# Will this change to a Trainium2 kernel pass its check?

The kernel runs 3 model parts in a row (fnetb, mingru, cerebras) on the 8 cores of one Trainium2 chip. It is written with Tile and Bass and kept as a source tree under src/, which a build step joins into one file. The check builds it, runs it in the instruction-level simulator with the race detector on, and compares the outputs with a reference. The source before the change passes.

## The change

~~~diff
--- a/src/cerebras/mix.py
+++ b/src/cerebras/mix.py
@@ -3,10 +3,10 @@
 from src.cerebras.spread import SLOTS, weight_left
 from src.common.env import ACT, ALU, P
 from src.common.turns import turn_blocks
-def weighted_sum(env, head, bank):
-    values, spread = env.get("values", "spread_p")
+def weighted_sum(env, head):
+    values, spread = env.get("values"), env.get("spread_p")[head]
     quads = SLOTS[head] // 4
-    ps = env.arena.bank("mix", bank, [P])
+    ps = env.arena.bank("mix", head, [P])
     for q in range(quads):
         for j in range(4):
             for group in range(4):
@@ -14,18 +14,16 @@
                 env.nc.tensor.matmul(ps[group * 32 : (group + 1) * 32, :], weight_left(spread, head, group, q, j),
                                      values[quad // QUADS][:, quad % QUADS, j, :], start=q == 0 and j == 0,
                                      stop=q == quads - 1 and j == 3)
-    return ps
+    env.live.setdefault("sums", {})[head] = ps
 def mix(env):
     nc, take = env.nc, env.arena.take
-    v, new, inverse = env.get("v", "new_weights", "inverse")
+    v, new, inverse, sums = env.get("v", "new_weights", "inverse", "sums")
     out, turned, every = take("cerebras.mix"), take("cerebras.mix_turned"), take("cerebras.all_mix")
     parity = env.consts.parity(nc.vector)
     with env.exchange.open(every[:]) as port:
         for head in range(2):
-            ps = weighted_sum(env, head, 2 + head)
-            nc.vector.scalar_tensor_tensor(v[:, head, :], v[:, head, :], new[head][:], ps[:], ALU.mult, ALU.add)
-            nc.scalar.activation(out[:, head, :], v[:, head, :], ACT.Copy, scale=inverse[head][:])
-        for head in range(2):
+            nc.vector.scalar_tensor_tensor(v[:, head, :], v[:, head, :], new[head][:], sums[head][:], ALU.mult, ALU.add)
+            nc.vector.tensor_scalar(out[:, head, :], v[:, head, :], inverse[head][:], None, ALU.mult)
             t = turn_blocks(env, 6 + head, [out[:, head, :]])
             if head == 0:
                 nc.vector.tensor_copy(turned[:, bass.ds(parity * 64, P)], t[:, 0, :])
--- a/src/cerebras/norms.py
+++ b/src/cerebras/norms.py
@@ -23,7 +23,7 @@
     x = env.get("all_x2")[:].rearrange("p r n -> p (r n)")
     normed, h = take("cerebras.normed_m"), take("cerebras.h_m")
     cols = [slice(i * 384, (i + 1) * 384) for i in range(4)]
-    moments, rstd = mean_and_rstd(env, [x[:, c] for c in cols], EPS)
+    moments, rstd = mean_and_rstd(env, [x[:, c] for c in cols], EPS, mark="x2")
     center(env, [normed[:, c] for c in cols], [x[:, c] for c in cols], moments, rstd)
     turn_out(env, normed[:], [h[:, m, :] for m in range(BLOCKS)], 0, "cerebras_g_m", "cerebras_b_m")
     env.put(cerebras_h_m=h)
--- a/src/cerebras/out_proj.py
+++ b/src/cerebras/out_proj.py
@@ -12,7 +12,7 @@
         accumulate(env, ps[:], [(heads[:, h * P : (h + 1) * P], w_o[:, h, :]) for h in range(HEADS)])
         add_rows(env, ps[:], env.consts.row("cerebras_b_o"))
         own = x[:, bass.ds((env.consts.number(nc.vector) % 4) * COLS, COLS)]
-        nc.vector.tensor_tensor(short[:], ps[:], own, ALU.add)
+        env.marks.set("mix", nc.vector.tensor_tensor(short[:], ps[:], own, ALU.add))
         port.all_gather(short[:])
         nc.vector.tensor_tensor(x2[:], ps[:], own, ALU.add)
         nc.gpsimd.tensor_tensor(x2[:], x2[:], env.get("bias_down")[:], ALU.add)
--- a/src/cerebras/plan.py
+++ b/src/cerebras/plan.py
@@ -13,7 +13,8 @@
     "w_up": ("wa", 18432, [4, CORE_HIDDEN], BF16, BLOCKS // 4),
     "w_down": ("wa", 0, [2, WIDTH], BF16, HIDDEN_BLOCKS // 2),
     "spread_q": ("wb", 0, [6144], BF16),
-    "spread_p": ("wb", 12288, [6144], BF16),
+    "spread_p0": ("wb", 12288, [4096], BF16),
+    "spread_p1": ("wb", 20480, [2048], BF16),
     "w_o": ("wb", 24576, [BLOCKS, COLS], BF16),
     "head_bias": ("const", 6144, [2, 2], F32),
     "head_rows": ("const", 6176, [2, 128], BF16),
@@ -24,7 +25,7 @@
     "v": ("act", 4096, [2, 128], F32),
     "scratch": ("act", 5120, [128], F32),
     "h": ("act", 6144, [2, BLOCKS, 128], BF16),
-    "weights": ("act", 12288, [2, 4, 4, 32], BF16),
+    "weights": ("act", 12288, [4, 4, 32], BF16, 2),
     "mix": ("act", 14336, [2, 128], BF16),
     "mix_turned": ("act", 14848, [COLS], BF16),
     "all_mix": ("act", 15360, [8, COLS], BF16),
--- a/src/cerebras/scores.py
+++ b/src/cerebras/scores.py
@@ -1,26 +1,23 @@
 from src.cerebras.spread import SLOTS, left, spread_query_view
 from src.common.env import ALU, P
 def clear_spread(env):
-    spread_q, spread_p = env.arena.take("cerebras.spread_q"), env.arena.take("cerebras.spread_p")
-    env.nc.vector.memset(spread_q[:], 0.0)
-    env.nc.vector.memset(spread_p[:], 0.0)
+    spread_q, spread_p = env.arena.take("cerebras.spread_q"), [env.arena.take(f"cerebras.spread_p{i}") for i in range(2)]
+    for tile in (spread_q, *spread_p):
+        env.nc.vector.memset(tile[:], 0.0)
     env.put(spread_q=spread_q, spread_p=spread_p)
 def spread_query(env):
     q, spread = env.get("q", "spread_q")
     for head in range(2):
         own = q[:, head, :].rearrange("p (g c) -> p g c", g=4)[:, :, : SLOTS[head]]
         env.nc.vector.tensor_copy(spread_query_view(spread, head), own)
-def scores(env):
+def scores(env, head):
     keys, spread = env.get("keys", "spread_q")
-    out = []
-    for head in range(2):
-        ps = env.arena.bank("scores", 2 + head, [P])
-        for slot in range(SLOTS[head]):
-            for group in range(4):
-                env.nc.tensor.matmul(ps[group * 32 : (group + 1) * 32, :], left(spread, head, group, slot),
-                                     keys[head][:, group * SLOTS[head] + slot, :], start=slot == 0, stop=slot == SLOTS[head] - 1)
-        out.append(ps)
-    env.put(scores=out)
+    ps = env.arena.bank("scores", 2 + head, [P])
+    for slot in range(SLOTS[head]):
+        for group in range(4):
+            env.nc.tensor.matmul(ps[group * 32 : (group + 1) * 32, :], left(spread, head, group, slot),
+                                 keys[head][:, group * SLOTS[head] + slot, :], start=slot == 0, stop=slot == SLOTS[head] - 1)
+    env.live.setdefault("scores", {})[head] = ps
 def new_scores(env):
     nc = env.nc
     q, k = env.get("q", "k")
@@ -29,7 +26,7 @@
     for head in range(2):
         ps = env.arena.bank("new", 6 + head, [P])
         nc.tensor.matmul(ps[:], q[:, head, :], k[:, head, :], start=True, stop=True)
-        score = env.arena.small("new_score", [1])
+        score = env.arena.small(f"new_score_{head}", [1])
         nc.vector.scalar_tensor_tensor(scratch[:], ps[:], 1.0, env.consts.ident32[:], ALU.mult, ALU.mult, accum_out=score[:])
         out.append(score)
     env.put(new_scores=out)
--- a/src/cerebras/softmax.py
+++ b/src/cerebras/softmax.py
@@ -1,32 +1,30 @@
 from src.cerebras.spread import SLOTS, spread_weight_view
 from src.common.env import ACT, ALU, BF16, P
-def softmax(env):
-    nc, small = env.nc, env.arena.small
-    scores, new = env.get("scores", "new_scores")
-    weights = env.arena.take("cerebras.weights")
-    new_weights, inverse = [], []
-    for head in range(2):
-        peak, fresh, total = small("peak", [1]), small("fresh", [1]), small("total", [1])
-        nc.vector.reduce_max(peak[:], scores[head][:], axis=env.axis_x)
-        nc.vector.tensor_scalar(peak[:], peak[:], new[head][:], -1.0, ALU.max, ALU.mult)
-        fourfold = scores[head][:].rearrange("p (i j) -> p j i", j=4).unsqueeze(2).broadcast_to([P, 4, 4, 32])
-        nc.scalar.activation(weights[:, head], fourfold, ACT.Exp, bias=peak[:], accum_out=total[:])
-        nc.scalar.activation(fresh[:], new[head][:], ACT.Exp, bias=peak[:])
-        nc.vector.scalar_tensor_tensor(total[:], total[:], 0.25, fresh[:], ALU.mult, ALU.add)
-        nc.vector.reciprocal(total[:], total[:])
-        new_weights.append(fresh)
-        inverse.append(total)
-    env.put(weights=weights, new_weights=new_weights, inverse=inverse)
-def spread_weights(env):
+def softmax(env, head):
     nc = env.nc
-    weights, spread = env.get("weights", "spread_p")
-    for head in range(2):
-        turned = env.arena.bank("weights", 4 + head, [4, P], BF16)
-        for j in range(4):
-            nc.tensor.transpose(turned[:, j, :], weights[:, head, j].rearrange("p d i -> p (d i)"), env.consts.ident[:])
-        n = SLOTS[head]
-        for s in range(4):
-            own = turned[s * 32 : (s + 1) * 32].rearrange("p j (g c) -> p g c j", g=4)[:, :, s:n:4, :]
-            out = spread_weight_view(spread, head, s)
-            nc.vector.tensor_copy(out, own) if s % 2 else nc.scalar.activation(out, own, ACT.Copy)
+    small = lambda name: env.arena.small(f"{name}_{head}", [1])
+    scores, new = env.get("scores")[head], env.get("new_scores")[head]
+    if head == 0:
+        env.put(weights=[env.arena.take("cerebras.weights", i) for i in range(2)], new_weights={}, inverse={})
+    weights = env.get("weights")[head]
+    peak, fresh, total = small("peak"), small("fresh"), small("total")
+    nc.vector.reduce_max(peak[:], scores[:], axis=env.axis_x)
+    nc.vector.tensor_scalar(peak[:], peak[:], new[:], -1.0, ALU.max, ALU.mult)
+    fourfold = scores[:].rearrange("p (i j) -> p j i", j=4).unsqueeze(2).broadcast_to([P, 4, 4, 32])
+    nc.scalar.activation(weights[:], fourfold, ACT.Exp, bias=peak[:], accum_out=total[:])
+    nc.scalar.activation(fresh[:], new[:], ACT.Exp, bias=peak[:])
+    nc.vector.scalar_tensor_tensor(total[:], total[:], 0.25, fresh[:], ALU.mult, ALU.add)
+    nc.vector.reciprocal(total[:], total[:])
+    env.get("new_weights")[head] = fresh
+    env.get("inverse")[head] = total
+def spread_weights(env, head):
+    nc = env.nc
+    weights, spread = env.get("weights")[head], env.get("spread_p")[head]
+    turned = env.arena.bank("weights", 4 + head, [4, P], BF16)
+    for j in range(4):
+        nc.tensor.transpose(turned[:, j, :], weights[:, j].rearrange("p d i -> p (d i)"), env.consts.ident[:])
+    for s in range(4):
+        own = turned[s * 32 : (s + 1) * 32].rearrange("p j (g c) -> p g c j", g=4)[:, :, s : SLOTS[head] : 4, :]
+        out = spread_weight_view(spread, head, s)
+        nc.scalar.activation(out, own, ACT.Copy) if head else nc.vector.tensor_copy(out, own)
 
--- a/src/cerebras/spread.py
+++ b/src/cerebras/spread.py
@@ -10,10 +10,10 @@
     return tile[:, at : at + 32]
 def spread_weight_view(tile, head, s):
     quads = SLOTS[head] // 4
-    first = tile[s * 32 : (s + 1) * 32, START[head] + s : START[head] + s + 1]
+    first = tile[s * 32 : (s + 1) * 32, s : s + 1]
     partitions = list(first.ap)[0]
     return bass.AP(first.tensor, first.offset, [list(partitions), [quads * 128, 4], [132, quads], [32, 4]])
 def weight_left(tile, head, group, quad, j):
-    at = START[head] + ((group * (SLOTS[head] // 4) + quad) * 4 + j) * 32
+    at = ((group * (SLOTS[head] // 4) + quad) * 4 + j) * 32
     return tile[:, at : at + 32]
 
--- a/src/common/consts.py
+++ b/src/common/consts.py
@@ -2,14 +2,15 @@
 from concourse import bass
 from concourse.masks import make_identity
 from src.common.env import BF16, CORES, F32, P
-from src.common.vectors import COLUMNS, EARLY_ROWS, ROWS, count, load_vectors
+from src.common.vectors import COLUMNS, EARLY_ROWS, FIRST_COLUMNS, ROWS, count, load_vectors
 BEFORE, NOT_BEFORE, ODD, EVEN = 0, 3, 6, 7
 PLAN = {
     "ident": ("const", 0, [P], BF16),
     "ident32": ("const", 256, [P], F32),
     "ones": ("const", 768, [P], BF16),
     "place_row": ("const", 1024, [9], F32),
-    "columns": ("const", 1088, [count(COLUMNS)], F32),
+    "columns_a": ("const", 1088, [count(COLUMNS[:FIRST_COLUMNS])], F32),
+    "columns_b": ("const", 1152, [count(COLUMNS[FIRST_COLUMNS:])], F32),
     "rows": ("const", 1536, [sum(n for _, n in ROWS)], BF16),
     "minus_half": ("const", 7520, [1], F32),
     "place_short": ("const", 7552, [9], BF16),
@@ -40,9 +41,9 @@
         self.load_place()
         self.vectors = load_vectors(env, nc.scalar)
     def column(self, name, block=0, n=1):
-        first, size = self.vectors.where[name]
+        columns, first, size = self.vectors.where[name]
         assert block + n <= size
-        return self.vectors.columns[:, first + block : first + block + n]
+        return columns[:, first + block : first + block + n]
     def row(self, name, first=0, n=None):
         rows, start, size = self.vectors.where[name]
         n = size - first if n is None else n
--- /dev/null
+++ b/src/common/tables.py
@@ -0,0 +1,4 @@
+def load_table(env, function):
+    spot = env.arena.small("table", [1])
+    env.nc.scalar.activation(spot[:], env.consts.ident32[:, 0:1], function)
+
--- a/src/common/turns.py
+++ b/src/common/turns.py
@@ -9,17 +9,15 @@
 def turn_out(env, row, outs, bank, gain, bias=None):
     nc, column = env.nc, env.consts.column
     blocks = len(outs)
-    half = (blocks + 1) // 2
-    for start in (0, half):
-        part = range(start, min(start + half, blocks))
-        turned = turn_blocks(env, bank + start // half, [row[:, every(blocks, m)] for m in part])
-        for m in part:
-            scale, shift = column(gain, m), column(bias, m) if bias else None
-            source = turned[:, m - start, :]
-            if m % 2:
-                nc.scalar.activation(outs[m], source, ACT.Identity, bias=shift if bias else 0.0, scale=scale)
-            elif bias:
-                nc.vector.tensor_scalar(outs[m], source, scale, shift, ALU.mult, ALU.add)
-            else:
-                nc.vector.tensor_scalar(outs[m], source, scale, None, ALU.mult)
+    turned = [env.arena.bank("turn", bank + i, [(blocks + 1) // 2, P], BF16) for i in range(2)]
+    for m, out in enumerate(outs):
+        source = turned[m % 2][:, m // 2, :]
+        nc.tensor.transpose(source, row[:, every(blocks, m)], env.consts.ident[:])
+        scale, shift = column(gain, m), column(bias, m) if bias else None
+        if m % 2:
+            nc.scalar.activation(out, source, ACT.Identity, bias=shift if bias else 0.0, scale=scale)
+        elif bias:
+            nc.vector.tensor_scalar(out, source, scale, shift, ALU.mult, ALU.add)
+        else:
+            nc.vector.tensor_scalar(out, source, scale, None, ALU.mult)
 
--- a/src/common/vectors.py
+++ b/src/common/vectors.py
@@ -1,5 +1,5 @@
 from types import SimpleNamespace
-from src.common.env import BF16, P
+from src.common.env import ACT, BF16, P
 from src.common.products import every
 COLUMNS = (
     ("fnetb_g_a0", 6), ("fnetb_b_a0", 6), ("fnetb_b_m0up", 12),
@@ -12,6 +12,7 @@
 )
 HEADS = ("cerebras_b_q", "cerebras_b_k")
 EARLY_ROWS = (("fnetb_g_b0", 768), ("fnetb_b_b0", 768))
+FIRST_COLUMNS = 2
 def count(columns):
     return sum(n for _, n in columns)
 def load_vectors(env, engine):
@@ -31,19 +32,20 @@
     with env.tc.tile_critical(done={(sem, 16 * len(loads)): [tile[:] for tile in (*tiles, heads)]}):
         for out, in_ in loads:
             engine.dma_start(out=out, in_=in_).then_inc(sem, 16)
-    return SimpleNamespace(where=where, heads=heads, columns=None)
-def spread_columns(env, bank):
+    return SimpleNamespace(where=where, heads=heads)
+def spread_columns(env, bank, first, last):
     nc, v = env.nc, env.consts.vectors
-    ps = env.arena.bank("columns", bank, [count(COLUMNS)])
+    total = count(COLUMNS[first:last])
+    ps = env.arena.bank("columns", bank, [total])
+    tile = env.arena.take("const.columns_a" if first == 0 else "const.columns_b")
     at = 0
-    for name, n in COLUMNS:
-        row, start, size = v.where[name]
-        v.where[name] = (at, n)
+    for name, n in COLUMNS[first:last]:
+        row, begin, size = v.where[name]
         for k in range(n):
-            nc.tensor.matmul(ps[:, at + k : at + k + 1], row[:, start:][:, every(n, k, 0, size)], env.consts.ones[:, :1], start=True, stop=True)
+            nc.tensor.matmul(ps[:, at + k : at + k + 1], row[:, begin:][:, every(n, k, 0, size)], env.consts.ones[:, :1], start=True, stop=True)
+        v.where[name] = (tile, at, n)
         at += n
-    v.columns = env.arena.take("const.columns")
-    nc.vector.tensor_copy(v.columns[:], ps[:])
+    nc.vector.tensor_copy(tile[:], ps[:])
 def turn_heads(env, bank):
     turned = env.arena.bank("heads", bank, [2, 3], dtype=BF16)
     env.nc.tensor.transpose(turned[:].rearrange("p v h -> p (v h)"), env.consts.vectors.heads[:], env.consts.ident[:6, :6])
@@ -55,5 +57,5 @@
     for first in range(0, n, step):
         ps = env.arena.bank("spread_row", bank, [step])
         nc.tensor.matmul(ps[:], env.consts.ones[:], env.consts.row(name, first, step), start=True, stop=True)
-        nc.vector.tensor_copy(out[:, first : first + step], ps[:])
+        nc.scalar.activation(out[:, first : first + step], ps[:], ACT.Copy)
 
--- a/src/fnetb/block.py
+++ b/src/fnetb/block.py
@@ -9,7 +9,9 @@
     for i, (f, slots) in enumerate(own_first(HIDDEN_BLOCKS, OWN_FIRST)):
         ps = env.arena.bank("up", i % 4, [slots.stop - slots.start, P])
         accumulate(env, ps[:], [(w_up[k][:, every(HIDDEN_BLOCKS, f)], x1[:, slots, k * P : (k + 1) * P]) for k in range(BLOCKS)])
-        nc.scalar.activation(hidden[:, f, slots, :], ps[:], ACT.Gelu_apprx_tanh, bias=c.column("fnetb_b_m0up", f))
+        done = nc.scalar.activation(hidden[:, f, slots, :], ps[:], ACT.Gelu_apprx_tanh, bias=c.column("fnetb_b_m0up", f))
+        if i == OWN_FIRST:
+            env.marks.set("x1", done)
     env.put(hidden=hidden)
 def down(env):
     x1, hidden, w_down = env.get("x1", "hidden", "fnetb_w_down")
--- a/src/fnetb/loads.py
+++ b/src/fnetb/loads.py
@@ -17,7 +17,7 @@
     env.put(fnetb_w_down=env.stream.rows("fnetb.w_down", "fnetb_w_m0down"))
 def spread_rows(env):
     gain, bias = env.arena.take("fnetb.gain"), env.arena.take("fnetb.bias")
-    spread_row(env, "fnetb_g_b0", gain, 6)
-    spread_row(env, "fnetb_b_b0", bias, 7)
+    spread_row(env, "fnetb_g_b0", gain, 0)
+    spread_row(env, "fnetb_b_b0", bias, 1)
     env.put(fnetb_gain=gain, fnetb_bias=bias)
 
--- a/src/mingru/block.py
+++ b/src/mingru/block.py
@@ -13,7 +13,9 @@
             accumulate(env, ps[-1][:], [(w[k][:, every(HIDDEN_BLOCKS, f)], h[:, slots, k * P : (k + 1) * P]) for k in range(BLOCKS)])
         out = hidden[:, f, slots, :]
         nc.scalar.activation(out, ps[0][:], ACT.Silu)
-        nc.vector.tensor_tensor(out, ps[1][:], out, ALU.mult)
+        gated = nc.vector.tensor_tensor(out, ps[1][:], out, ALU.mult)
+        if i == OWN_FIRST:
+            env.marks.set("h_m", gated)
     env.put(hidden=hidden)
 def down(env):
     x1, hidden, w_down = env.get("mingru_x1", "hidden", "mingru_w_down")
--- a/src/mingru/recurrence.py
+++ b/src/mingru/recurrence.py
@@ -27,7 +27,9 @@
             nc.scalar.activation(k, gate[:, 0, :], ACT.Tanh, bias=bias[:, c : c + 1], scale=0.5)
             nc.gpsimd.tensor_scalar(f, k, -0.5, 0.5, ALU.mult, ALU.add)
             nc.gpsimd.tensor_scalar(k, k, 0.5, 0.5, ALU.mult, ALU.add)
-            nc.vector.scalar_tensor_tensor(f, update[:, 0, :], consts.column("mingru_b_u", c), f, ALU.add, ALU.mult)
+            gated = nc.vector.scalar_tensor_tensor(f, update[:, 0, :], consts.column("mingru_b_u", c), f, ALU.add, ALU.mult)
+            if (slot, c) == (OTHER, 0):
+                env.marks.set("h", gated)
             if before:
                 scans(*before)
             before = (c, slot)
--- a/src/schedule.py
+++ b/src/schedule.py
@@ -3,13 +3,15 @@
 from src.cerebras import norms as cerebras_norms
 from src.cerebras.cache import load_keys, load_values, turn_keys
 from src.cerebras.hand_over import hand_over
-from src.cerebras.mix import mix
+from src.cerebras.mix import mix, weighted_sum
 from src.cerebras.out_proj import out_proj as cerebras_out
 from src.cerebras.qkv import key, query, value
 from src.cerebras.scores import clear_spread, new_scores, scores, spread_query
 from src.cerebras.softmax import softmax, spread_weights
+from src.common.env import ACT
 from src.common.outputs import store_columns, store_tokens
-from src.common.vectors import spread_columns
+from src.common.tables import load_table
+from src.common.vectors import COLUMNS, FIRST_COLUMNS, spread_columns
 from src.fnetb import block as fnetb_block
 from src.fnetb import loads as fnetb_loads
 from src.fnetb.norm_a import norm_a
@@ -29,74 +31,89 @@
     return lambda env: load_values(env, range(first, last))
 def hold(mark):
     return lambda env: env.stream.hold(mark)
+def table(function):
+    return lambda env: load_table(env, function)
 STAGES = (
     ("f.load", fnetb_loads.load_transform),
     ("short", lambda env: env.stream.shorten()),
     ("f.load", fnetb_loads.load_up),
+    ("f.turn", turn_time),
+    ("f.mix_time", mix_time),
+    ("f.columns", lambda env: spread_columns(env, 7, 0, FIRST_COLUMNS)),
+    ("f.mix_width", mix_width),
+    ("f.rows", fnetb_loads.spread_rows),
+    ("f.norm_a", norm_a),
+    ("f.columns", lambda env: spread_columns(env, 7, FIRST_COLUMNS, len(COLUMNS))),
+    ("table", table(ACT.Gelu_apprx_tanh)),
+    ("f.up", fnetb_block.up),
+    ("hold", hold("x1")),
     ("f.load", fnetb_loads.load_down),
     ("m.load", mingru_loads.load_gates),
-    ("f.turn", turn_time),
-    ("f.mix_time", mix_time),
-    ("f.mix_width", mix_width),
-    ("f.columns", lambda env: spread_columns(env, 7)),
-    ("c.load", keys_in(0, 4)),
-    ("m.load", mingru_loads.load_side_and_out),
-    ("c.load", keys_in(4, 7)),
-    ("f.norm_a", norm_a),
-    ("f.rows", fnetb_loads.spread_rows),
+    ("f.down", fnetb_block.down),
     ("c.bias", cerebras_loads.pick_biases),
     ("m.place", lambda env: env.consts.spread_place(7)),
-    ("f.up", fnetb_block.up),
-    ("f.down", fnetb_block.down),
-    ("c.keys", keys_turned(0, "aaaaaa")),
     ("f.norm_b", norm_b),
-    ("m.load", mingru_loads.load_gate_up),
-    ("m.load", mingru_loads.load_down),
+    ("hold", hold("f.sums")),
+    ("m.load", mingru_loads.load_side_and_out),
+    ("c.load", keys_in(0, 2)),
+    ("table", table(ACT.Silu)),
     ("m.norm_a", mingru_norms.norm_a),
     ("m.scans", local_scans),
+    ("hold", hold("h")),
+    ("c.load", keys_in(2, 7)),
+    ("m.load", mingru_loads.load_gate_up),
     ("m.share_ends", share_ends),
     ("m.side", side_branch),
     ("m.weigh", weigh_scans),
-    ("c.keys", keys_turned(6, "aaaa")),
+    ("c.keys", keys_turned(0, "aaaaaa")),
     ("m.start", start_states),
-    ("hold", hold("ends")),
-    ("c.load", keys_in(7, 8)),
-    ("c.load", cerebras_loads.load_q),
     ("m.finish", finish_scans),
     ("m.out", out_proj),
     ("hold", hold("m.sums")),
+    ("m.load", mingru_loads.load_down),
+    ("c.keys", keys_turned(6, "aaaaa")),
+    ("m.norm_m", mingru_norms.norm_m),
+    ("m.gate_up", mingru_block.gate_up),
+    ("hold", hold("h_m")),
+    ("c.load", keys_in(7, 10)),
+    ("c.load", cerebras_loads.load_q),
     ("c.load", cerebras_loads.load_kv),
-    ("c.keys", keys_turned(10, "aaaaa")),
-    ("m.norm_m", mingru_norms.norm_m),
-    ("c.load", keys_in(8, 12)),
-    ("c.load", values_in(0, 3)),
-    ("f.store", lambda env: store_tokens(env, 0, env.get("y0")[:])),
-    ("m.gate_up", mingru_block.gate_up),
     ("c.clear", clear_spread),
     ("m.down", mingru_block.down),
     ("c.clear", cerebras_norms.clear_slots),
     ("c.hand_over", hand_over),
-    ("c.keys", keys_turned(15, "adadadada")),
+    ("c.keys", keys_turned(11, "adadad")),
+    ("hold", hold("y1")),
+    ("c.load", keys_in(10, 12)),
+    ("c.keys", keys_turned(17, "adadada")),
     ("c.norm_a", cerebras_norms.norm_a),
     ("hold", hold("x")),
-    ("c.load", values_in(3, 9)),
+    ("c.load", values_in(0, 12)),
     ("c.load", cerebras_loads.load_out),
-    ("c.load", values_in(9, 12)),
-    ("c.load", cerebras_loads.load_up),
     ("c.bias", cerebras_loads.spread_bias_down),
     ("c.query", query),
     ("c.query", spread_query),
-    ("c.scores", scores),
     ("c.key", key),
     ("c.new", new_scores),
+    ("table", table(ACT.Exp)),
+    ("c.scores", lambda env: scores(env, 0)),
+    ("c.scores", lambda env: scores(env, 1)),
+    ("c.softmax", lambda env: softmax(env, 0)),
     ("c.value", value),
+    ("c.softmax", lambda env: softmax(env, 1)),
+    ("c.weights", lambda env: spread_weights(env, 0)),
+    ("c.weights", lambda env: spread_weights(env, 1)),
+    ("table", table(ACT.Gelu_apprx_tanh)),
+    ("c.mix", lambda env: weighted_sum(env, 0)),
+    ("c.mix", lambda env: weighted_sum(env, 1)),
+    ("c.mix", mix),
+    ("f.store", lambda env: store_tokens(env, 0, env.get("y0")[:])),
+    ("c.out", cerebras_out),
+    ("hold", hold("mix")),
+    ("c.load", cerebras_loads.load_up),
     ("c.load", cerebras_loads.load_down),
-    ("c.softmax", softmax),
-    ("c.weights", spread_weights),
-    ("c.mix", mix),
-    ("c.out", cerebras_out),
+    ("c.norm_m", cerebras_norms.norm_m),
     ("m.store", lambda env: store_tokens(env, 1, env.get("y1")[:])),
-    ("c.norm_m", cerebras_norms.norm_m),
     ("c.up", cerebras_block.up),
     ("c.down", cerebras_block.down),
     ("c.store", lambda env: store_columns(env, 2, env.get("y2")[:], env.arena.take("cerebras.box"))),
~~~

## Review

Which files does src/ hold?

~~~text
$ wc -l src/*
    1 src/NAME
  206 src/build.py
   26 src/cerebras/block.py
   51 src/cerebras/cache.py
   30 src/cerebras/config.py
    5 src/cerebras/hand_over.py
   37 src/cerebras/loads.py
   36 src/cerebras/mix.py
   29 src/cerebras/norms.py
   19 src/cerebras/out_proj.py
   42 src/cerebras/plan.py
   29 src/cerebras/qkv.py
   35 src/cerebras/scores.py
   31 src/cerebras/softmax.py
   18 src/cerebras/spread.py
   41 src/common/arena.py
   71 src/common/consts.py
   24 src/common/env.py
   65 src/common/exchange.py
   31 src/common/halves.py
   35 src/common/norms.py
   11 src/common/ordering.py
   14 src/common/outputs.py
   14 src/common/products.py
   37 src/common/stream.py
   24 src/common/turns.py
   58 src/common/vectors.py
   23 src/fnetb/block.py
   17 src/fnetb/config.py
   22 src/fnetb/loads.py
   14 src/fnetb/norm_a.py
   13 src/fnetb/norm_b.py
   21 src/fnetb/plan.py
   36 src/fnetb/transform.py
   24 src/main.py
   26 src/mingru/block.py
   45 src/mingru/chain.py
   22 src/mingru/config.py
   11 src/mingru/loads.py
   15 src/mingru/norms.py
   14 src/mingru/out_proj.py
   33 src/mingru/plan.py
   56 src/mingru/recurrence.py
  108 src/schedule.py
 1520 total
~~~

The last result listed the files of src/ with their lengths, 1520 lines in total. How does src/common/arena.py place tiles, banks and small tiles, and does it reuse a slot for a repeated name?

~~~text
$ cat -n src/common/arena.py | sed -n '1,41p'
1	from math import prod
2	from concourse import bass
3	from src.common.env import BF16, F32, P
4	ZONES = {
5	    "const": (0, 8192),
6	    "key": (8192, 49152),
7	    "val": (57344, 49152),
8	    "wa": (106496, 36864),
9	    "wb": (143360, 36864),
10	    "act": (180224, 30720),
11	}
12	BANK_BYTES = 2048
13	BANKS = 8
14	SIZE = {BF16: 2, F32: 4}
15	class Arena:
16	    def __init__(self, tc, stack, plans):
17	        self.sbuf = stack.enter_context(tc.tile_pool(name="arena", bufs=1))
18	        self.psum = stack.enter_context(tc.tile_pool(name="banks", bufs=1, space=bass.MemoryType.PSUM))
19	        self.small_pool = stack.enter_context(tc.tile_pool(name="small", bufs=2))
20	        self.plan = {f"{layer}.{name}": spec for layer, plan in plans.items() for name, spec in plan.items()}
21	        for name, (zone, at, shape, dtype, *copies) in self.plan.items():
22	            need = prod(shape) * SIZE[dtype] * (copies[0] if copies else 1)
23	            assert at % 32 == 0 and at + need <= ZONES[zone][1], f"{name} does not fit in zone {zone}: {at} + {need}"
24	        self.serial = 0
25	    def label(self, name):
26	        self.serial += 1
27	        return f"{name.replace('.', '_')}_{self.serial}"
28	    def take(self, name, copy=0, parts=P):
29	        zone, at, shape, dtype, *copies = self.plan[name]
30	        assert copy < (copies[0] if copies else 1)
31	        offset = ZONES[zone][0] + at + copy * prod(shape) * SIZE[dtype]
32	        label = self.label(name)
33	        return self.sbuf.tile([parts, *shape], dtype, name=label, tag=label, offset=offset)
34	    def take_all(self, name):
35	        return [self.take(name, i) for i in range(self.plan[name][4])]
36	    def bank(self, name, bank, shape=(512,), dtype=F32, parts=P):
37	        assert prod(shape) * SIZE[dtype] <= (BANKS - bank) * BANK_BYTES
38	        label = self.label(f"ps_{name}")
39	        return self.psum.tile([parts, *shape], dtype, name=label, tag=label, offset=bank * BANK_BYTES)
40	    def small(self, tag, shape, dtype=F32, parts=P):
41	        return self.small_pool.tile([parts, *shape], dtype, name=tag, tag=tag)
~~~

arena.py lines 25 to 41 give each arena tile and bank its own tag at a fixed offset, while small tiles of one name share a tag in a pool with bufs=2. The file listing gave src/schedule.py 108 lines. What do lines 80 to 108 hold, and how are the stages run?

~~~text
$ cat -n src/schedule.py | sed -n '80,108p'
80	    ("c.norm_a", cerebras_norms.norm_a),
81	    ("hold", hold("x")),
82	    ("c.load", values_in(3, 9)),
83	    ("c.load", cerebras_loads.load_out),
84	    ("c.load", values_in(9, 12)),
85	    ("c.load", cerebras_loads.load_up),
86	    ("c.bias", cerebras_loads.spread_bias_down),
87	    ("c.query", query),
88	    ("c.query", spread_query),
89	    ("c.scores", scores),
90	    ("c.key", key),
91	    ("c.new", new_scores),
92	    ("c.value", value),
93	    ("c.load", cerebras_loads.load_down),
94	    ("c.softmax", softmax),
95	    ("c.weights", spread_weights),
96	    ("c.mix", mix),
97	    ("c.out", cerebras_out),
98	    ("m.store", lambda env: store_tokens(env, 1, env.get("y1")[:])),
99	    ("c.norm_m", cerebras_norms.norm_m),
100	    ("c.up", cerebras_block.up),
101	    ("c.down", cerebras_block.down),
102	    ("c.store", lambda env: store_columns(env, 2, env.get("y2")[:], env.arena.take("cerebras.box"))),
103	)
104	def run(env):
105	    with env.tc.manual_schedule():
106	        for name, stage in STAGES:
107	            with env.nc.named_scope(name):
108	                stage(env)
~~~

schedule.py lines 104 to 108 run stages in order under manual_schedule. The change splits the column tile and alters where each name points. Which lines of src/common/vectors.py define COLUMNS, and with how many columns in total?

~~~text
$ cat -n src/common/vectors.py | sed -n '1,58p'
1	from types import SimpleNamespace
2	from src.common.env import BF16, P
3	from src.common.products import every
4	COLUMNS = (
5	    ("fnetb_g_a0", 6), ("fnetb_b_a0", 6), ("fnetb_b_m0up", 12),
6	    ("mingru_g_a", 6), ("mingru_b_u", 6), ("mingru_b_f", 6), ("mingru_g_m", 6),
7	    ("cerebras_g_a", 12), ("cerebras_b_a", 12),
8	    ("cerebras_g_m", 12), ("cerebras_b_m", 12), ("cerebras_b_up", 6),
9	)
10	ROWS = (
11	    ("fnetb_b_m0down", 768), ("mingru_b_o", 768), ("cerebras_b_o", 192), ("cerebras_b_v", 384), ("cerebras_b_down", 192),
12	)
13	HEADS = ("cerebras_b_q", "cerebras_b_k")
14	EARLY_ROWS = (("fnetb_g_b0", 768), ("fnetb_b_b0", 768))
15	def count(columns):
16	    return sum(n for _, n in columns)
17	def load_vectors(env, engine):
18	    ins, take = env.ins, env.arena.take
19	    where, loads, tiles = {}, [], []
20	    for tile, names in (("const.column_rows", [(name, n * P) for name, n in COLUMNS]), ("const.rows", ROWS), ("const.early_rows", EARLY_ROWS)):
21	        tile = take(tile, parts=1)
22	        tiles.append(tile)
23	        at = 0
24	        for name, n in names:
25	            loads.append((tile[:, at : at + n], ins[name].rearrange("(o n) -> o n", o=1)))
26	            where[name] = (tile, at, n)
27	            at += n
28	    heads = take("const.heads", parts=6)
29	    loads += [(heads[3 * i : 3 * i + 3, :], ins[name].rearrange("(h e) -> h e", e=P)) for i, name in enumerate(HEADS)]
30	    sem = env.tc.alloc_semaphore("vectors")
31	    with env.tc.tile_critical(done={(sem, 16 * len(loads)): [tile[:] for tile in (*tiles, heads)]}):
32	        for out, in_ in loads:
33	            engine.dma_start(out=out, in_=in_).then_inc(sem, 16)
34	    return SimpleNamespace(where=where, heads=heads, columns=None)
35	def spread_columns(env, bank):
36	    nc, v = env.nc, env.consts.vectors
37	    ps = env.arena.bank("columns", bank, [count(COLUMNS)])
38	    at = 0
39	    for name, n in COLUMNS:
40	        row, start, size = v.where[name]
41	        v.where[name] = (at, n)
42	        for k in range(n):
43	            nc.tensor.matmul(ps[:, at + k : at + k + 1], row[:, start:][:, every(n, k, 0, size)], env.consts.ones[:, :1], start=True, stop=True)
44	        at += n
45	    v.columns = env.arena.take("const.columns")
46	    nc.vector.tensor_copy(v.columns[:], ps[:])
47	def turn_heads(env, bank):
48	    turned = env.arena.bank("heads", bank, [2, 3], dtype=BF16)
49	    env.nc.tensor.transpose(turned[:].rearrange("p v h -> p (v h)"), env.consts.vectors.heads[:], env.consts.ident[:6, :6])
50	    return turned
51	def spread_row(env, name, out, bank):
52	    nc = env.nc
53	    n = out.shape[1]
54	    step = 384 if n % 384 == 0 else n
55	    for first in range(0, n, step):
56	        ps = env.arena.bank("spread_row", bank, [step])
57	        nc.tensor.matmul(ps[:], env.consts.ones[:], env.consts.row(name, first, step), start=True, stop=True)
58	        nc.vector.tensor_copy(out[:, first : first + step], ps[:])
~~~

The change places columns_b at const 1152 below rows at const 1536. Which further tiles does src/common/consts.py place in the const zone?

~~~text
$ cat -n src/common/consts.py | sed -n '1,71p'
1	import numpy as np
2	from concourse import bass
3	from concourse.masks import make_identity
4	from src.common.env import BF16, CORES, F32, P
5	from src.common.vectors import COLUMNS, EARLY_ROWS, ROWS, count, load_vectors
6	BEFORE, NOT_BEFORE, ODD, EVEN = 0, 3, 6, 7
7	PLAN = {
8	    "ident": ("const", 0, [P], BF16),
9	    "ident32": ("const", 256, [P], F32),
10	    "ones": ("const", 768, [P], BF16),
11	    "place_row": ("const", 1024, [9], F32),
12	    "columns": ("const", 1088, [count(COLUMNS)], F32),
13	    "rows": ("const", 1536, [sum(n for _, n in ROWS)], BF16),
14	    "minus_half": ("const", 7520, [1], F32),
15	    "place_short": ("const", 7552, [9], BF16),
16	    "place": ("const", 7584, [9], F32),
17	    "column_rows": ("wb", 0, [P * count(COLUMNS)], BF16),
18	    "heads": ("act", 29440, [P], BF16),
19	    "early_rows": ("act", 12288, [sum(n for _, n in EARLY_ROWS)], BF16),
20	}
21	def place_table():
22	    rows = []
23	    for c in range(CORES):
24	        before = [float(q < c // 2) for q in range(3)]
25	        rows.append([*before, *(1.0 - b for b in before), float(c % 2), float(1 - c % 2), float(c % 2)])
26	    return np.array(rows, np.float32)
27	class Consts:
28	    def __init__(self, env):
29	        nc, arena = env.nc, env.arena
30	        self.env = env
31	        self.numbers = {engine: engine.partition_id() for engine in (nc.sync, nc.scalar, nc.vector)}
32	        self.ident32 = arena.take("const.ident32")
33	        make_identity(nc, self.ident32[:])
34	        self.ident = arena.take("const.ident")
35	        nc.vector.tensor_copy(self.ident[:], self.ident32[:])
36	        self.ones = arena.take("const.ones", parts=1)
37	        nc.vector.memset(self.ones[:], 1.0)
38	        self.minus_half = arena.take("const.minus_half")
39	        nc.vector.memset(self.minus_half[:], -0.5)
40	        self.load_place()
41	        self.vectors = load_vectors(env, nc.scalar)
42	    def column(self, name, block=0, n=1):
43	        first, size = self.vectors.where[name]
44	        assert block + n <= size
45	        return self.vectors.columns[:, first + block : first + block + n]
46	    def row(self, name, first=0, n=None):
47	        rows, start, size = self.vectors.where[name]
48	        n = size - first if n is None else n
49	        return rows[:, start + first : start + first + n]
50	    def number(self, engine):
51	        return self.numbers[engine]
52	    def parity(self, engine):
53	        return self.number(engine) % 2
54	    def load_place(self):
55	        env = self.env
56	        table = env.nc.inline_tensor(place_table(), name="places")
57	        number = self.number(env.nc.scalar)
58	        self.x_own = env.arena.take("fnetb.x_own")
59	        self.place_row = env.arena.take("const.place_row", parts=1)
60	        sem = env.tc.alloc_semaphore("place")
61	        with env.tc.tile_critical(done={(sem, 32): [self.place_row[:], self.x_own[:]]}):
62	            env.nc.scalar.dma_start(out=self.x_own[:], in_=env.ins["fnetb_x"][bass.ds(number * P, P), :]).then_inc(sem, 16)
63	            env.nc.scalar.dma_start(out=self.place_row[:], in_=table[bass.ds(number, 1), :]).then_inc(sem, 16)
64	    def spread_place(self, bank):
65	        nc, arena = self.env.nc, self.env.arena
66	        short = arena.take("const.place_short", parts=1)
67	        nc.vector.tensor_copy(short[:], self.place_row[:])
68	        ps = arena.bank("place", bank, [9])
69	        nc.tensor.matmul(ps[:], self.ones[:], short[:], start=True, stop=True)
70	        self.place = arena.take("const.place")
71	        nc.vector.tensor_copy(self.place[:], ps[:])
~~~

The change also reorders the key loads and turns. Which slot does each key or value chunk take, and which chunks must be loaded before a turn?

~~~text
$ cat -n src/cerebras/cache.py | sed -n '1,51p'
1	from concourse import bass
2	from src.common.env import ACT, P
3	from src.common.turns import turn_blocks
4	QUADS = 4
5	FULL = 8
6	KEY_CHUNKS = (8, 4)
7	RAW = [("raw_key", 0), ("raw_key", 1), ("raw_key", 2), ("raw_key", 3), ("raw_val", 0), ("raw_val", 1), ("raw_val", 2),
8	       ("raw_key", 0), ("raw_val", 0), ("raw_val", 1), ("raw_val", 2), ("raw_wa", 0)]
9	def one_head(env, source, shared):
10	    parity = env.consts.parity(env.nc.sync)
11	    if shared:
12	        return source[bass.ds(parity * 64, 64), 1:2, :, :].rearrange("n o t e -> (n o) t e")
13	    return source[:, bass.ds(parity * 2, 1), :, :].rearrange("n o t e -> (n o) t e")
14	def load_values(env, chunks):
15	    n = 4 * QUADS
16	    for chunk in chunks:
17	        tile = env.arena.take("cerebras.values", chunk)
18	        env.live.setdefault("values", {})[chunk] = tile
19	        shared = chunk >= FULL
20	        first = n * (chunk - FULL * shared)
21	        head = one_head(env, env.ins["cerebras_v_past"], shared)[first : first + n]
22	        rows = head.rearrange("(g s) (i j) e -> s i g (j e)", s=4, j=4)
23	        env.stream.load(tile, [(tile[s * 32 : (s + 1) * 32].rearrange("p g j e -> p g (j e)"), rows[s]) for s in range(4)])
24	def load_keys(env, chunks):
25	    for chunk in chunks:
26	        name, slot = RAW[chunk]
27	        tile = env.arena.take(f"cerebras.{name}", slot)
28	        env.live.setdefault("raw_keys", {})[chunk] = tile
29	        shared = chunk >= KEY_CHUNKS[0]
30	        head = one_head(env, env.ins["cerebras_k_past"], shared)
31	        if shared:
32	            first = 16 * (chunk - KEY_CHUNKS[0])
33	            pieces = [(tile[h * 64 : (h + 1) * 64], head[:, h * 64 + first : h * 64 + first + 16, :]) for h in range(2)]
34	        else:
35	            pieces = [(tile[:], head[:, 16 * chunk : 16 * (chunk + 1), :])]
36	        env.stream.load(tile, pieces)
37	def turn_keys(env, groups, engines):
38	    keys, raw = env.live.setdefault("keys", {}), env.get("raw_keys")
39	    for group, engine in zip(groups, engines, strict=True):
40	        chunk, half = divmod(group, 2)
41	        head = int(chunk >= KEY_CHUNKS[0])
42	        if head not in keys:
43	            keys[head] = env.arena.take(("cerebras.keys_full", "cerebras.keys_shared")[head])
44	        turned = turn_blocks(env, 6 + group % 2, [raw[chunk][:, 8 * half + t, :] for t in range(8)], "keys")
45	        first = 8 * (group - 2 * KEY_CHUNKS[0] * head)
46	        if head:
47	            out = keys[1][:].rearrange("p n (h t) -> p h n t", h=2)[:, :, :, first : first + 8]
48	            source = turned[:].rearrange("p t (h n) -> p h n t", h=2)
49	        else:
50	            out, source = keys[0][:, :, first : first + 8], turned[:].rearrange("p t n -> p n t")
51	        env.nc.vector.tensor_copy(out, source) if engine == "d" else env.nc.scalar.activation(out, source, ACT.Copy)
~~~

cache.py lines 7 and 8 put chunks 5 and 9 both in raw_val copy 1, and lines 39 to 44 give group 11 to chunk 5, half 1. The file listing gave src/common/exchange.py 65 lines. How does the exchange count its semaphores and use its queues?

~~~text
$ cat -n src/common/exchange.py | sed -n '1,65p'
1	from contextlib import contextmanager
2	from concourse import mybir
3	from concourse.replica_groups import get_cc_xor_peer_info
4	from src.common.env import ALU, CORES
5	GROUP = [list(range(CORES))]
6	ARMS = 128
7	def engines_to(distance):
8	    return 16 if distance < 4 else 8
9	class Exchange:
10	    def __init__(self, env):
11	        self.env = env
12	        self.turn = 0
13	    @contextmanager
14	    def open(self, dst, stream=None):
15	        if stream is None:
16	            self.turn += 1
17	            stream = f"turn_{self.turn % 2}"
18	        with self.env.tc.collective(replica_groups=GROUP, alternate_barrier_sems=True, shared_outs=[dst], sems=1,
19	                                    stream=stream) as cc:
20	            yield Port(self.env, cc, dst)
21	class Port:
22	    def __init__(self, env, cc, dst):
23	        self.env, self.cc, self.dst = env, cc, dst
24	        (self.arrived,) = cc.sems
25	    def arms(self, *engines):
26	        for arm in self.env.tc.SwitchCoreId([mybir.EngineType.Pool, *engines], n=ARMS):
27	            yield arm, arm.logical % CORES
28	    def send(self, arm, distance, dst, src):
29	        peer = get_cc_xor_peer_info(arm.logical, distance)
30	        self.cc.remote_dma(dst, src, remote_sem=self.arrived, pid=peer.peer_pid, routing_id=peer.peer_routing_id,
31	                           dma_engine_mask=peer.peer_dma_mask)
32	    def receive(self, total):
33	        self.cc.wait_inc(self.arrived, total, acquire=[self.dst])
34	    def swap(self, src):
35	        for arm, _ in self.arms():
36	            self.send(arm, 1, self.dst, src)
37	        self.receive(16)
38	    def to_same_parity(self, src):
39	        for arm, rank in self.arms():
40	            for distance in (2, 4, 6):
41	                self.send(arm, distance, self.dst[:, rank // 2, :], src)
42	        self.receive(sum(map(engines_to, (2, 4, 6))))
43	    def to_first(self, src, store_own, store_rest):
44	        for arm, rank in self.arms(mybir.EngineType.SP):
45	            if rank:
46	                self.send(arm, rank, self.dst[:, rank, :], src)
47	            else:
48	                self.cc.wait_entry_barrier(synchronizes=[self.dst])
49	                store_own()
50	                self.receive(sum(engines_to(r) for r in range(1, CORES)))
51	                store_rest()
52	    def from_first(self, src, keep_own):
53	        for arm, rank in self.arms():
54	            if rank:
55	                self.cc.wait_entry_barrier(synchronizes=[self.dst])
56	                self.receive(engines_to(rank))
57	            else:
58	                for distance in (4, 5, 6, 7, 2, 3, 1):
59	                    self.send(arm, distance, self.dst, src)
60	                keep_own()
61	    def all_gather(self, src):
62	        self.receive(self.cc.remote_dma_broadcast_einops(self.dst, src, remote_sem=self.arrived, repeat="R p f -> S p R f"))
63	    def all_to_all(self, src):
64	        total = self.cc.remote_dma_broadcast_einops(self.dst, src, remote_sem=self.arrived, rearrange="R p (S f) -> S p R f")
65	        self.receive(total)
~~~

Bank numbers are passed as arguments. Which banks do the stages in src/ take?

~~~text
$ grep -rnE 'bank\(|turn_blocks\(|turn_out\(|turn_heads\(|spread_row\(|small\(|OWN_FIRST|rows\(|SLOTS =|START =|def every|def own_first' src
src/common/products.py:1:def every(n, i, first=0, last=None):
src/common/products.py:9:def add_rows(env, out, row):
src/common/products.py:11:def own_first(blocks, split):
src/common/halves.py:11:            ps = env.arena.bank("other", 2 + c)
src/common/halves.py:20:        ps = env.arena.bank("own", 4 + c)[:, :CHUNK]
src/common/arena.py:36:    def bank(self, name, bank, shape=(512,), dtype=F32, parts=P):
src/common/arena.py:40:    def small(self, tag, shape, dtype=F32, parts=P):
src/common/stream.py:25:    def rows(self, name, source, first=0, last=None):
src/common/consts.py:68:        ps = arena.bank("place", bank, [9])
src/common/vectors.py:37:    ps = env.arena.bank("columns", bank, [count(COLUMNS)])
src/common/vectors.py:47:def turn_heads(env, bank):
src/common/vectors.py:48:    turned = env.arena.bank("heads", bank, [2, 3], dtype=BF16)
src/common/vectors.py:51:def spread_row(env, name, out, bank):
src/common/vectors.py:56:        ps = env.arena.bank("spread_row", bank, [step])
src/common/turns.py:3:def turn_blocks(env, bank, blocks, name="turn"):
src/common/turns.py:5:    turned = env.arena.bank(name, bank, [len(blocks), rows], BF16)
src/common/turns.py:9:def turn_out(env, row, outs, bank, gain, bias=None):
src/common/turns.py:15:        turned = turn_blocks(env, bank + start // half, [row[:, every(blocks, m)] for m in part])
src/common/norms.py:5:    rstd = env.arena.small("rstd", [1])
src/common/norms.py:11:    stats = arena.small("stats", [len(chunks), 6])
src/common/norms.py:16:    moments = arena.small("moments", [2])
src/common/norms.py:21:    shift = env.arena.small("shift", [1])
src/common/norms.py:31:    total = env.arena.small("squares", [1])
src/common/norms.py:35:    turn_out(env, normed, out, bank, gain)
src/fnetb/config.py:10:OWN_FIRST = 6
src/fnetb/norm_a.py:12:        turn_out(env, normed[:], outs, 0, "fnetb_g_a0", "fnetb_b_a0")
src/fnetb/block.py:4:from src.fnetb.config import BLOCKS, CHUNK, HIDDEN_BLOCKS, OWN_FIRST
src/fnetb/block.py:9:    for i, (f, slots) in enumerate(own_first(HIDDEN_BLOCKS, OWN_FIRST)):
src/fnetb/block.py:10:        ps = env.arena.bank("up", i % 4, [slots.stop - slots.start, P])
src/fnetb/block.py:22:        add_rows(env, out, env.consts.row("fnetb_b_m0down", cols.start, CHUNK))
src/fnetb/loads.py:15:    env.put(fnetb_w_up=env.stream.rows("fnetb.w_up", "fnetb_w_m0up"))
src/fnetb/loads.py:17:    env.put(fnetb_w_down=env.stream.rows("fnetb.w_down", "fnetb_w_m0down"))
src/fnetb/loads.py:18:def spread_rows(env):
src/fnetb/loads.py:20:    spread_row(env, "fnetb_g_b0", gain, 6)
src/fnetb/loads.py:21:    spread_row(env, "fnetb_b_b0", bias, 7)
src/fnetb/transform.py:9:        ps = turn_blocks(env, i, [time[:, i, every(TIME_BLOCKS, k)] for k in range(TIME_BLOCKS)])
src/fnetb/transform.py:15:    sums = [env.arena.bank("mix", 2 + j, [2, 256]) for j in range(3)]
src/fnetb/transform.py:27:    outs = [env.arena.bank("width", 5 + c) for c in range(2)]
src/mingru/chain.py:6:SLOTS = (slice(0, 2), slice(2, 3))
src/mingru/chain.py:17:        either = env.arena.small("either", [2, N])
(73 lines in all)
~~~

The arena passes offset= to pool.tile. Which pages of docs/ say how a tile at a fixed offset waits for an overlapping tile?

~~~text
$ grep -rnE 'offset.*(overlap|tile|pool)|overlap.*(tile|wait|release)|manual_schedule|add_manual_dep|tile_critical' docs
(library or docs, not printed)
~~~

A grep in docs/ pointed to docs/trainium-docs/programming-models/02-tile.md, lines 48 to 61 and 86 to 91. Group 11 reads chunk 5, and the changed schedule loads chunk 9 before group 11 is turned. What does Tile do with such a read?

~~~text
$ cat -n docs/trainium-docs/programming-models/02-tile.md | sed -n '40,100p'
(library or docs, not printed)
~~~

02-tile.md line 48 says that a first write waits for the last use of earlier tiles on its bytes. So chunk 9 waits for group 11. Where do SP instructions, swaps and other exchanges stand in src/?

~~~text
$ grep -rnE 'nc\.sync|exchange\.open|port\.|EngineType|def down|def gate_up|def hand_over|def clear_slots|def add_halves|def send_halves|def store' src
src/common/halves.py:9:    with env.exchange.open(theirs[:]) as port:
src/common/halves.py:17:        port.swap(mine[:])
src/common/halves.py:26:def add_halves(env, own, theirs, out):
src/common/outputs.py:2:def store_tokens(env, index, y):
src/common/outputs.py:6:    with env.exchange.open(box[:, :, :], "store") as port:
src/common/outputs.py:7:        port.to_first(y, lambda: nc.sync.dma_start(out=rows[:, 0, :], in_=y),
src/common/outputs.py:8:                      lambda: nc.sync.dma_start(out=rows[:, 1:, :], in_=box[:, 1:, :]))
src/common/outputs.py:9:def store_columns(env, index, y, box):
src/common/outputs.py:12:    with env.exchange.open(box[:], "store") as port:
src/common/outputs.py:13:        port.to_first(y, lambda: nc.sync.dma_start(out=columns[:, 0, :], in_=y),
src/common/outputs.py:14:                      lambda: nc.sync.dma_start(out=columns[:, 1:, :], in_=box[:, 1:, :]))
src/common/stream.py:21:                self.env.nc.sync.dma_start(out=out, in_=in_).then_inc(sem, 16)
src/common/consts.py:31:        self.numbers = {engine: engine.partition_id() for engine in (nc.sync, nc.scalar, nc.vector)}
src/common/exchange.py:26:        for arm in self.env.tc.SwitchCoreId([mybir.EngineType.Pool, *engines], n=ARMS):
src/common/exchange.py:44:        for arm, rank in self.arms(mybir.EngineType.SP):
src/fnetb/norm_a.py:8:    with env.exchange.open(x1[:, OTHER, :]) as port:
src/fnetb/norm_a.py:13:        port.swap(x1[:, OWN, :])
src/fnetb/block.py:14:def down(env):
src/mingru/chain.py:12:    with env.exchange.open(all_ends[:]) as port:
src/mingru/chain.py:22:        port.to_same_parity(ends[:].rearrange("p s c -> p (s c)"))
src/mingru/block.py:5:def gate_up(env):
src/mingru/block.py:18:def down(env):
src/mingru/norms.py:7:    with env.exchange.open(h[:, OTHER, :]) as port:
src/mingru/norms.py:10:        port.swap(h[:, OWN, :])
src/cerebras/mix.py:23:    with env.exchange.open(every[:]) as port:
src/cerebras/mix.py:35:        port.all_gather(turned[:])
src/cerebras/hand_over.py:1:def hand_over(env):
src/cerebras/hand_over.py:3:    with env.exchange.open(x[:]) as port:
src/cerebras/hand_over.py:4:        port.from_first(y1[:], lambda: env.nc.gpsimd.tensor_copy(x[:], y1[:]))
src/cerebras/block.py:12:def down(env):
src/cerebras/block.py:16:    with env.exchange.open(parts[:]) as port:
src/cerebras/block.py:22:        port.all_to_all(partial[:])
src/cerebras/cache.py:10:    parity = env.consts.parity(env.nc.sync)
src/cerebras/out_proj.py:10:    with env.exchange.open(all_x2[:]) as port:
src/cerebras/out_proj.py:16:        port.all_gather(short[:])
src/cerebras/loads.py:7:    full = bass.ds(env.consts.parity(env.nc.sync) * (2 * P), P)
src/cerebras/norms.py:6:def clear_slots(env):
~~~

The changed schedule puts load_q and load_kv between chunk 9's load and group 11, and stream loads go to SP (stream.py line 21), but query, key and value come after group 11. The search showed no exchange on SP in between: hand_over.py line 4 uses from_first, whose arms exchange.py line 53 opens on Pool alone. No cycle was found on the printed lines. The value stage now stands between softmax of head 0 and of head 1, while scores lie in banks 2 and 3. Which banks and engines does src/cerebras/qkv.py use?

~~~text
$ cat -n src/cerebras/qkv.py | sed -n '1,29p'
1	from src.cerebras.config import BLOCKS, SCALE
2	from src.common.env import ACT, ALU, P
3	from src.common.products import accumulate, add_rows
4	def column_projection(env, w, head, bank):
5	    h, w = env.get("cerebras_h", w)
6	    ps = env.arena.bank("project", bank, [P])
7	    accumulate(env, ps[:], [(w[:, b, head * P : (head + 1) * P], h[:, head, b, :]) for b in range(BLOCKS)])
8	    return ps
9	def query(env):
10	    q, bias = env.arena.take("cerebras.q"), env.get("head_bias")
11	    for head in range(2):
12	        ps = column_projection(env, "cerebras_w_q", head, head)
13	        env.nc.vector.tensor_scalar(q[:, head, :], ps[:], bias[:, 0, head : head + 1], SCALE, ALU.add, ALU.mult)
14	    env.put(q=q)
15	def key(env):
16	    k, bias = env.arena.take("cerebras.k"), env.get("head_bias")
17	    for head in range(2):
18	        ps = column_projection(env, "cerebras_w_k", head, 4 + head)
19	        env.nc.scalar.activation(k[:, head, :], ps[:], ACT.Identity, bias=bias[:, 1, head : head + 1])
20	    env.put(k=k)
21	def value(env):
22	    h, w_v, rows = env.get("cerebras_h", "cerebras_w_v", "head_rows")
23	    v = env.arena.take("cerebras.v")
24	    for head in range(2):
25	        ps = env.arena.bank("v", head, [P])
26	        accumulate(env, ps[:], [(h[:, head, b, :], w_v[:, b, head * P : (head + 1) * P]) for b in range(BLOCKS)])
27	        add_rows(env, ps[:], rows[:, head, :])
28	        env.nc.scalar.activation(v[:, head, :], ps[:], ACT.Copy)
29	    env.put(v=v)
~~~

qkv.py line 25 puts v in banks 0 and 1, apart from scores in banks 2 and 3. Whether a Switch on Pool binds SP and PE and the bytes left for the small pool both stay open. Chunk 9's wait for group 11 weighs most. What does the check return?

## Verdict

1. The change reorders loads and stages, splits columns, spread_p and weights, and adds holds and table activations.
2. Main risk: cache.py lines 7-8 put chunks 5 and 9 in raw_val copy 1, and line 40 gives group 11 to chunk 5. Before, groups up to 14 were turned before keys_in(8, 12). Now keys_in(7, 10) precedes group 11.
3. By 02-tile.md line 48 the load waits for the last use, so no bad read follows. The SP queue stalls until PE turns group 11.
4. The stages between need w_down, loaded earlier, and Pool exchanges (exchange.py lines 34 and 53), so no cycle was found; whether a Pool Switch binds SP stays open, likely harmless.
5. Columns: 12 and 90 floats give 1088-1136 and 1152-1512, below rows at 1536; norm_a reads the first part, and the second is made before up.
6. Value uses banks 0 and 1 (qkv.py line 25), scores 2 and 3, weights 4 and 5; the sums follow value.
7. Open: small-pool capacity, likely harmless.

Forecast: passes.

## The check

~~~text
tile_stack_fnetb_mingru_cerebras.py: 43 modules, 1379 lines
Relative error of output 0 in the simulator: 3.581e-03
Relative error of output 1 in the simulator: 6.007e-03
Relative error of output 2 in the simulator: 7.166e-03
1 passed
~~~

## What the pass rests on

The check passed with relative errors of 3.581e-03, 6.007e-03 and 7.166e-03, so the late turn of group 11 has no cycle. Chunk 9 must wait on SP for that turn, while mingru down, earlier on PE, needs its w_down load ahead of chunk 9 on SP. What does the check return with w_down loaded behind chunk 9?

In src/schedule.py the load of the mingru w_down stands ahead of keys_in(7, 10) on the SP queue. Chunk 9 takes chunk 5's bytes (cache.py lines 7 and 8), so its load waits until PE has turned group 11, which is written after m.down. With w_down behind chunk 9, m.down on PE waits for w_down, w_down waits on SP for chunk 9, and chunk 9 waits for group 11 behind m.down. The scheduler should find this cycle at the build.

~~~diff
--- a/src/schedule.py
+++ b/src/schedule.py
@@ -70,12 +70,12 @@
     ("m.finish", finish_scans),
     ("m.out", out_proj),
     ("hold", hold("m.sums")),
-    ("m.load", mingru_loads.load_down),
     ("c.keys", keys_turned(6, "aaaaa")),
     ("m.norm_m", mingru_norms.norm_m),
     ("m.gate_up", mingru_block.gate_up),
     ("hold", hold("h_m")),
     ("c.load", keys_in(7, 10)),
+    ("m.load", mingru_loads.load_down),
     ("c.load", cerebras_loads.load_q),
     ("c.load", cerebras_loads.load_kv),
     ("c.clear", clear_spread),
~~~

A deadlock at the build is likely: Tile's scheduler should stop with a message on tile slots, naming the wait for raw_val copy 1, before any core runs.

~~~text
tile_stack_fnetb_mingru_cerebras.py: 43 modules, 1379 lines
E   concourse.bass_interp.DeadlockException: Deadlock detected!
E   Tile cerebras_raw_val_192_2655 (needed by I-5060, InstRemoteWaitInc from src/common/stream.py:18) is waiting for a slot of tag 'cerebras_raw_val_192' (without tag= or offset=, a tile's tag is its name) of pool 'arena' (bufs=1); live tiles on the bytes of that tag's free slots: cerebras_raw_val_125_1494.
E   If tiles on the same bytes must be live at the same time, give one of them other bytes, for example with offset= or a larger ring window.
Core 0 deadlocked waiting for tile slot cerebras_raw_val_192_2655 (space=SB, bytes=524288, tag=Some("cerebras_raw_val_192_arena_95")) in I-5060
(cores stuck: [0]; every core's waits and its program are in check.log)
1 failed
~~~

## Why

In src/cerebras/cache.py, key chunks 5 and 9 share raw_val copy 1, and group 11 turns the second half of chunk 5. The changed src/schedule.py writes keys_in(7, 10) before that turn, so chunk 9's load on SP waits for group 11's transposes, which stand behind m.down on PE. The mingru w_down load stands ahead of chunk 9 on SP, and this version passed. With it behind keys_in(7, 10), the build deadlocked: a raw_val tile waited for the bytes of a live one. The message names neither chunk nor m.down, and no run isolates the change's other orders or buffers. Before the change and in the version that passed, w_down was loaded ahead of chunk 9; with w_down behind chunk 9 and group 11 turned after m.down, the build deadlocked.

Read before the verdict: src/common/arena.py:1-41, src/schedule.py:80-108, src/common/vectors.py:1-58, src/common/consts.py:1-71, src/cerebras/cache.py:1-51, src/common/exchange.py:1-65, docs/trainium-docs/programming-models/02-tile.md:40-100, src/cerebras/qkv.py:1-29.
